# Will this change to a Trainium2 kernel pass its check?

The kernel runs 3 model parts in a row (bertl, mixerl, mpt1b) on the 8 cores of one Trainium2 chip. It is written with Tile and Bass and kept as a source tree under src/, which a build step joins into one file. The check builds it, runs it in the instruction-level simulator with the race detector on, and compares the outputs with a reference. The source before the change passes.

## The change

~~~diff
--- a/src/bertl/attention.py
+++ b/src/bertl/attention.py
@@ -14,49 +14,42 @@
     s.dve.wait(s.pe.mark(nc.tensor.matmul(out, lhsT=a["vecs0"][:], rhs=a["ident"][:22, :22], start=True, stop=True)))
     k.free[7] = s.dve.mark(nc.vector.tensor_copy(out=a["cols0"][:], in_=out))
     s.act.wait(k.free[7])
-def head(k, b):
-    names = [f"x{j}" for j in range(5 * b, 5 * b + 5)] + [f"xT{b}", "ident", "wq", "wk", "wv", "cols0", "v", "bv"]
-    with Section(k, f"head{b}") as s:
-        if b == 0:
-            for j in range(3):
-                inproj.flip_tile(k, j)
-            columns_early(k)
-            run(inproj.queries_keys(k, 0, 0))
-            for j in range(3, 5):
-                inproj.flip_tile(k, j)
-            run(inproj.queries_keys(k, 0, 320))
-            scores.split(k, 0)
-            run(inproj.values(k, 0))
-        else:
-            other = scores.both(k, 0, ((0, 4), (4, 1)))
-            for j in range(5, 10):
-                inproj.flip_tile(k, j, dve=False)
-                run(other, 1)
-            weave(inproj.queries_keys(k, 1, 0), other, 2)
-            weave(inproj.queries_keys(k, 1, 320), other, 2)
-            scores.split(k, 1)
-            weave(inproj.values(k, 1), other, 1)
-            run(other)
-            names += ["part"]
-        _uses(k, s, names + QK + (["nm"] if b else ["vecs0"]), range(4))
 QK = ["q0", "q1", "kk", "k0", "k1"]
-STEP = ["q0", "q1", "k0", "k1", "v"]
-NORM = ["ls", "rec"]
-def block0(k):
-    with Section(k, "block0") as s:
+def head0(k):
+    with Section(k, "head0") as s:
+        for j in range(3):
+            inproj.flip_tile(k, j)
+        columns_early(k)
+        run(inproj.queries_keys(k, 0, 0))
+        for j in range(3, 5):
+            inproj.flip_tile(k, j)
+        run(inproj.queries_keys(k, 0, 320))
+        _uses(k, s, [f"x{j}" for j in range(5)] + ["xT0", "ident", "wq", "wk", "cols0", "vecs0", "q0", "kk"], range(4))
+def head1(k):
+    with Section(k, "head1") as s:
+        scores.split(k, 0)
+        other = scores.both(k, 0, ((0, 4), (4, 1)))
+        for j in range(5, 8):
+            inproj.flip_tile(k, j, dve=False)
+            run(other, 2)
+        weave(inproj.queries_keys(k, 1, 0), other, 2)
+        for j in range(8, 10):
+            inproj.flip_tile(k, j, dve=False)
+            run(other, 2)
+        weave(inproj.queries_keys(k, 1, 320), other, 2)
+        scores.split(k, 1)
+        run(other)
         other = scores.both(k, 1, ((0, 1), (1, 4)))
-        weave(probs.mixed(k, 0, 0, 3, k.a["mixA"], 0), other)
-        weave(probs.mixed(k, 0, 3, 2, k.a["mixA"], 3), other)
+        for b in range(2):
+            weave(inproj.values(k, b), other, 2)
         run(other)
-        _uses(k, s, STEP + NORM + ["kk", "nm", "part", "ident", "mixA"], [2, 3])
-def tile5(k):
-    with Section(k, "tile5") as s:
-        run(probs.mixed(k, 1, 0, 1, k.a["mixA"], 5))
-        _uses(k, s, STEP + NORM + ["mixA"], [2])
-def group_b(k, steps):
-    if k.mix_b is None:
-        k.mix_b = probs.mixed(k, 1, 1, 4, k.a["mixB"], 0)
-    with Section(k, "group_b") as s:
-        run(k.mix_b, steps)
-        _uses(k, s, STEP + ([] if steps else NORM + ["mixB"]), [2])
+        names = [f"x{j}" for j in range(5, 10)] + ["xT0", "xT1", "ident", "wq", "wk", "wv", "cols0", "v", "bv", "nm", "part"]
+        _uses(k, s, names + QK, range(4))
+def mix(k, chunk):
+    if k.mixing is None:
+        k.mixing = probs.pipeline(k)
+    with Section(k, f"mix{chunk}") as s:
+        while next(k.mixing) < chunk:
+            pass
+        _uses(k, s, [], [])
 
--- a/src/bertl/probs.py
+++ b/src/bertl/probs.py
@@ -1,47 +1,63 @@
 from src.common.ctx import ACT, ALU
 LAG = 2
-def mixed(k, b, t0, n, mix, m0):
-    nc, a = k.nc, k.a
+CHUNKS = ((0, 0, 3, "A", 0, 2), (0, 3, 2, "A", 3, 1), (1, 0, 1, "A", 5, 0), (1, 1, 4, "B", 0, 0))
+def score(k, c, r):
+    nc, a, s = k.nc, k.a, k.s
+    b, t0, n = CHUNKS[c][:3]
     w = n * 128
     cols = slice((5 * b + t0) * 128, (5 * b + t0 + n) * 128)
-    steps = []
-    for r in range(5 + LAG):
-        s = k.s
-        if r < 5:
-            i = k.pair_turn = (k.pair_turn + 1) % 2
-            pair = a.pairs[i]
-            keys = slice((5 * b + r) * 128, (5 * b + r + 1) * 128)
-            s.pe.wait(k.free[2 * i], k.row_ready[b])
-            for h in range(2):
-                mm = nc.tensor.matmul(pair[:, h, :w], lhsT=a[f"k{h}"][:, keys], rhs=a[f"q{h}"][:, cols], start=True, stop=True)
-            slot = k.p_turn = (k.p_turn + 1) % 4
-            k.used |= {f"p{slot}", i}
-            s.act.wait(s.pe.mark(mm), k.p_free[slot])
-            e = s.act.mark(nc.scalar.activation(out=a[f"p{slot}"][:, :, :w], in_=pair[:, :, :w], func=ACT.Exp, scale=0.125))
-            k.free[2 * i] = k.free[2 * i + 1] = e
-            steps.append((e, slot))
-        if r >= LAG:
-            e, slot = steps[r - LAG]
-            k.used.add(f"p{slot}")
-            s.pe.wait(e, k.free[4], k.free[5], k.v_ready[b])
-            for h in range(2):
-                lhsT = a["v"][:, 5 * b + r - LAG, 128 * h : 128 * h + 128]
-                mm = nc.tensor.matmul(a.bank(4 + h)[:, :w], lhsT=lhsT, rhs=a[f"p{slot}"][:, h, :w], start=r == LAG, stop=r == 4 + LAG)
-            k.p_free[slot] = s.pe.mark(mm)
-        yield
-    s = k.s
-    s.act.wait(k.p_free[slot])
-    ls, rec = a["ls"][:, :w], a["rec"][:, :w]
-    nc.scalar.activation(out=ls[0:64], in_=a.bank(4)[64:128, :w], func=ACT.Ln)
-    m = s.act.mark(nc.scalar.activation(out=ls[64:128], in_=a.bank(5)[0:64, :w], func=ACT.Ln))
-    s.act.wait(m, k.free[4], k.free[5])
-    e = s.act.mark(nc.scalar.activation(out=rec, in_=ls, func=ACT.Exp, scale=-1.0))
-    s.dve.wait(e)
+    keys = slice((5 * b + r) * 128, (5 * b + r + 1) * 128)
+    i = k.pair_turn = (k.pair_turn + 1) % 2
+    slot = k.p_turn = (k.p_turn + 1) % 4
+    s.pe.wait(k.free[2 * i], k.row_ready[b])
+    for h in range(2):
+        mm = nc.tensor.matmul(a.pairs[i][:, h, :w], lhsT=a[f"k{h}"][:, keys], rhs=a[f"q{h}"][:, cols], start=True, stop=True)
+    s.act.wait(s.pe.mark(mm), k.p_free[slot])
+    e = s.act.mark(nc.scalar.activation(out=a[f"p{slot}"][:, :, :w], in_=a.pairs[i][:, :, :w], func=ACT.Exp, scale=0.125))
+    k.free[2 * i] = k.free[2 * i + 1] = e
+    k.used |= {f"p{slot}", i, "q0", "q1", "k0", "k1"}
+    return e, slot
+def add(k, c, r, e, slot):
+    nc, a, s = k.nc, k.a, k.s
+    b, _, n = CHUNKS[c][:3]
+    w, bank = n * 128, 4 + 2 * (c % 2)
+    s.pe.wait(e, k.free[bank], k.free[bank + 1], k.v_ready[b])
+    for h in range(2):
+        lhsT = a["v"][:, 5 * b + r, 128 * h : 128 * h + 128]
+        mm = nc.tensor.matmul(a.bank(bank + h)[:, :w], lhsT=lhsT, rhs=a[f"p{slot}"][:, h, :w], start=r == 0, stop=r == 4)
+    k.p_free[slot] = k.summed = s.pe.mark(mm)
+    k.used |= {f"p{slot}", bank // 2, "v"}
+def divide(k, c):
+    nc, a, s = k.nc, k.a, k.s
+    _, _, n, group, m0, _ = CHUNKS[c]
+    w, bank = n * 128, 4 + 2 * (c % 2)
+    b0, b1, ls, rec = a.bank(bank)[:, :w], a.bank(bank + 1)[:, :w], a["ls"][:64, :w], a["rec"][:, :w]
+    s.act.wait(k.summed, k.rec_free)
+    s.act.wait(s.act.mark(nc.scalar.activation(out=ls, in_=b0[64:128], func=ACT.Ln)))
+    e = s.act.mark(nc.scalar.activation(out=rec[0:64], in_=ls, func=ACT.Exp, scale=-1.0))
+    s.dve.wait(k.summed, k.rec_free)
+    m = s.dve.mark(nc.vector.reciprocal(out=rec[64:128], in_=b1[0:64]))
     view = "p (j s q) -> p j s q"
-    out = mix[:].rearrange("p s (j q) -> p j s q", q=16)[:, m0 : m0 + n]
-    for h in range(2):
+    out = a["mix" + group][:].rearrange("p s (j q) -> p j s q", q=16)[:, m0 : m0 + n]
+    for h, src, wait in ((1, b1, m), (0, b0, e)):
         hp = slice(64 * h, 64 * h + 64)
-        src = a.bank(4 + h)[hp, :w].rearrange(view, s=8, q=16)
-        k.free[4 + h] = s.dve.mark(nc.vector.tensor_tensor(out=out[hp], in0=src, in1=rec[hp].rearrange(view, s=8, q=16), op=ALU.mult))
-    yield
+        s.dve.wait(wait)
+        i0, i1 = (x[hp].rearrange(view, s=8, q=16) for x in (src, rec))
+        k.free[bank + h] = k.rec_free = s.dve.mark(nc.vector.tensor_tensor(out=out[hp], in0=i0, in1=i1, op=ALU.mult))
+    k.used |= {bank // 2, "ls", "rec", "mix" + group}
+def pipeline(k):
+    steps = [(c, r) for c in range(len(CHUNKS)) for r in range(5)]
+    made, due, done = [], {}, -1
+    for i in range(len(steps) + LAG):
+        if i < len(steps):
+            made.append(score(k, *steps[i]))
+        if i >= LAG:
+            c, r = steps[i - LAG]
+            add(k, c, r, *made[i - LAG])
+            if r == 4:
+                due[i + CHUNKS[c][5]] = c
+        if i in due:
+            done = due[i]
+            divide(k, done)
+        yield done
 
--- a/src/common/ctx.py
+++ b/src/common/ctx.py
@@ -14,5 +14,5 @@
         self.p_free = [None] * 4
         self.used = set()
         self.xt_ready, self.qk_ready, self.v_ready, self.split_ready, self.row_ready = {}, {}, {}, {}, {}
-        self.mix_b = None
+        self.mixing = self.summed = self.rec_free = None
 
--- a/src/schedule.py
+++ b/src/schedule.py
@@ -49,25 +49,23 @@
 def first_link(k):
     a = k.a
     with Link(k, "attention", 4, [a[n][:] for n in ("recvA", "recvB", "allxA0", "allxA1")]) as link:
-        attention.head(k, 0)
-        attention.head(k, 1)
+        attention.head0(k)
+        attention.head1(k)
         rows.residual(k)
         rows.biases(k)
-        attention.block0(k)
-        attention.tile5(k)
+        attention.mix(k, 2)
         link.scatter(a["recvA"][:], a["mixA"][:], "R p S t -> S p R t")
-        attention.group_b(k, 4)
-        rows.out_proj(k, "A")
-        attention.group_b(k, None)
+        attention.mix(k, 3)
         k.nc.scalar.preload_act_table_set("gelu_apprx_tanh_and_others")
         link.scatter(a["recvB"][:], a["mixB"][:], "R p S t -> S p R t")
+        rows.out_proj(k, "A")
+        rows.out_proj(k, "B")
         rows.flip(k, "A")
         for c in range(2):
             link.gather(a[f"allxA{c}"][:], a["x1TA"][:, c], "R p k t -> S p R k t")
 def second_link(k):
     a = k.a
     with Link(k, "tokens", 9, [a["allxB"][:], *(a[f"rp{j}"][:] for j in range(6)), a["ht"][:], a["ot"][:]]) as link:
-        rows.out_proj(k, "B")
         for m in range(4):
             up(k, "wu", "allxA0", "hidA0", m, "bertl")
         rows.flip(k, "B")
~~~

## Review

Nothing has been printed yet beyond the change itself, which rewrites attention.py and probs.py, moves out_proj B into first_link and splits heads differently. What does src/bertl/attention.py hold before the change, above all the helper _uses and the imports?

~~~text
$ cat -n src/bertl/attention.py | sed -n '1,70p'
1	from src.bertl import inproj, probs, scores
2	from src.common.order import run, weave
3	from src.common.section import Section
4	def _uses(k, s, names, pairs):
5	    names = names + [n for n in sorted(k.used, key=str) if isinstance(n, str)]
6	    pairs = sorted({*pairs, *(n for n in k.used if not isinstance(n, str))})
7	    k.used.clear()
8	    for line in (s.pe, s.act, s.dve, s.pool):
9	        if line.n:
10	            s.ends(line.last(), *(k.a[n] for n in names), *(k.a.pairs[i] for i in pairs))
11	def columns_early(k):
12	    nc, a, s = k.nc, k.a, k.s
13	    out = a.bank(7)[:, :22]
14	    s.dve.wait(s.pe.mark(nc.tensor.matmul(out, lhsT=a["vecs0"][:], rhs=a["ident"][:22, :22], start=True, stop=True)))
15	    k.free[7] = s.dve.mark(nc.vector.tensor_copy(out=a["cols0"][:], in_=out))
16	    s.act.wait(k.free[7])
17	def head(k, b):
18	    names = [f"x{j}" for j in range(5 * b, 5 * b + 5)] + [f"xT{b}", "ident", "wq", "wk", "wv", "cols0", "v", "bv"]
19	    with Section(k, f"head{b}") as s:
20	        if b == 0:
21	            for j in range(3):
22	                inproj.flip_tile(k, j)
23	            columns_early(k)
24	            run(inproj.queries_keys(k, 0, 0))
25	            for j in range(3, 5):
26	                inproj.flip_tile(k, j)
27	            run(inproj.queries_keys(k, 0, 320))
28	            scores.split(k, 0)
29	            run(inproj.values(k, 0))
30	        else:
31	            other = scores.both(k, 0, ((0, 4), (4, 1)))
32	            for j in range(5, 10):
33	                inproj.flip_tile(k, j, dve=False)
34	                run(other, 1)
35	            weave(inproj.queries_keys(k, 1, 0), other, 2)
36	            weave(inproj.queries_keys(k, 1, 320), other, 2)
37	            scores.split(k, 1)
38	            weave(inproj.values(k, 1), other, 1)
39	            run(other)
40	            names += ["part"]
41	        _uses(k, s, names + QK + (["nm"] if b else ["vecs0"]), range(4))
42	QK = ["q0", "q1", "kk", "k0", "k1"]
43	STEP = ["q0", "q1", "k0", "k1", "v"]
44	NORM = ["ls", "rec"]
45	def block0(k):
46	    with Section(k, "block0") as s:
47	        other = scores.both(k, 1, ((0, 1), (1, 4)))
48	        weave(probs.mixed(k, 0, 0, 3, k.a["mixA"], 0), other)
49	        weave(probs.mixed(k, 0, 3, 2, k.a["mixA"], 3), other)
50	        run(other)
51	        _uses(k, s, STEP + NORM + ["kk", "nm", "part", "ident", "mixA"], [2, 3])
52	def tile5(k):
53	    with Section(k, "tile5") as s:
54	        run(probs.mixed(k, 1, 0, 1, k.a["mixA"], 5))
55	        _uses(k, s, STEP + NORM + ["mixA"], [2])
56	def group_b(k, steps):
57	    if k.mix_b is None:
58	        k.mix_b = probs.mixed(k, 1, 1, 4, k.a["mixB"], 0)
59	    with Section(k, "group_b") as s:
60	        run(k.mix_b, steps)
61	        _uses(k, s, STEP + ([] if steps else NORM + ["mixB"]), [2])
~~~

Lines 4 to 10 show that _uses ends the listed tiles and bank pairs at line.last() of each engine line whose n is not 0, together with those in k.used, and line 1 shows the imports inproj, probs and scores. How does src/schedule.py order the sections, links and row functions?

~~~text
$ cat -n src/schedule.py | sed -n '1,80p'
1	from src.bertl import attention, rows
2	from src.bertl import config as bertl
3	from src.bertl import loads as bertl_loads
4	from src.bertl import plan as bertl_plan
5	from src.common import consts, mlp, plan, stream
6	from src.common.arena import Arena, plan_of
7	from src.common.ctx import BF, Ctx
8	from src.common.exchange import Link
9	from src.common.section import Sems
10	from src.mixerl import channels, tokens
11	from src.mixerl import config as mixerl
12	from src.mixerl import loads as mixerl_loads
13	from src.mixerl import plan as mixerl_plan
14	from src.mpt1b import loads as mpt1b_loads
15	from src.mpt1b import plan as mpt1b_plan
16	from src.mpt1b import rows as mpt1b_rows
17	from src.mpt1b.config import LAG, PIECES
18	def run(tc, ins, outs):
19	    k = Ctx(tc, ins, outs)
20	    k.a = Arena(tc.nc, plan_of([plan.PLAN, bertl_plan.PLAN, mixerl_plan.PLAN, mpt1b_plan.PLAN]))
21	    k.sems, k.stream = Sems(tc), stream.Stream(k)
22	    k.every = [tc.nc.dram_tensor(f"every{i}", list(o.shape), BF) for i, o in enumerate(outs[:2])]
23	    k.pieces = [tc.nc.dram_tensor(f"piece{i}", [128, 512], BF) for i in range(len(PIECES))]
24	    with tc.manual_schedule():
25	        tc.nc.scalar.preload_act_table_set("natural_log_exp_and_others")
26	        consts.matrices(k)
27	        bertl_loads.head(k)
28	        k.pid = tc.nc.sync.partition_id()
29	        bertl_loads.own_rows(k)
30	        k.stream.use(stream.BODY)
31	        bertl_loads.rest(k)
32	        bertl_loads.vectors(k, "vecs1", mixerl.VECS)
33	        mixerl_loads.weights(k)
34	        first_link(k)
35	        second_link(k)
36	        third_link(k)
37	        fourth_link(k)
38	def up(k, w, x, hid, m, layer):
39	    cols, col = ("cols0", bertl.COL["b_up"]) if layer == "bertl" else ("cols1", mixerl.COL["b_c0up"])
40	    mlp.up(k, k.a[w], k.a[x], k.a[hid], m, k.a[cols], col)
41	def send_part(k, link, dst, src):
42	    link.scatter(k.a[dst][:], k.a[src][:], "R (S q) n -> S (R q) n", S=8)
43	def rows_out(k, link, i, first, last, src):
44	    dst = k.every[i][128 * first : 128 * last, :].rearrange("(j r q) c -> j r q c", r=8, q=16)
45	    link.gather(dst, src, "R (j q) c -> S j R q c", q=16)
46	def copy_out(k, i, tiles):
47	    for j in tiles:
48	        k.nc.sync.dma_start(out=k.outs[i][128 * j : 128 * j + 128, :], in_=k.every[i][128 * j : 128 * j + 128, :])
49	def first_link(k):
50	    a = k.a
51	    with Link(k, "attention", 4, [a[n][:] for n in ("recvA", "recvB", "allxA0", "allxA1")]) as link:
52	        attention.head(k, 0)
53	        attention.head(k, 1)
54	        rows.residual(k)
55	        rows.biases(k)
56	        attention.block0(k)
57	        attention.tile5(k)
58	        link.scatter(a["recvA"][:], a["mixA"][:], "R p S t -> S p R t")
59	        attention.group_b(k, 4)
60	        rows.out_proj(k, "A")
61	        attention.group_b(k, None)
62	        k.nc.scalar.preload_act_table_set("gelu_apprx_tanh_and_others")
63	        link.scatter(a["recvB"][:], a["mixB"][:], "R p S t -> S p R t")
64	        rows.flip(k, "A")
65	        for c in range(2):
66	            link.gather(a[f"allxA{c}"][:], a["x1TA"][:, c], "R p k t -> S p R k t")
67	def second_link(k):
68	    a = k.a
69	    with Link(k, "tokens", 9, [a["allxB"][:], *(a[f"rp{j}"][:] for j in range(6)), a["ht"][:], a["ot"][:]]) as link:
70	        rows.out_proj(k, "B")
71	        for m in range(4):
72	            up(k, "wu", "allxA0", "hidA0", m, "bertl")
73	        rows.flip(k, "B")
74	        link.gather(a["allxB"][:], a["x1TB"][:], "R p k t -> S p R k t")
75	        consts.columns(k, "vecs1", "cols1", 5)
76	        rows.keep(k, "A")
77	        for j in range(3):
78	            mlp.down(k, a["wd"], a["hidA0"], j, a[f"part{j}"])
79	            send_part(k, link, f"rp{j}", f"part{j}")
80	        for m in range(4):
~~~

The attention.py lines showed where _uses reads and clears k.used but not how a section orders its instructions against tiles. What do Section and its method ends do in src/common/section.py, and what does a mark or wait mean there?

~~~text
$ cat -n src/common/section.py | sed -n '1,80p'
1	class Line:
2	    def __init__(self, section, eng, sem):
3	        self.section, self.eng, self.sem, self.n, self.seen = section, eng, sem, 0, {}
4	    def mark(self, inst):
5	        inst.then_inc(self.sem, 1)
6	        self.n += 1
7	        return self, self.n
8	    def wait(self, *marks):
9	        for m in marks:
10	            if m is not None and m[0].section is self.section and self.seen.get(m[0], 0) < m[1]:
11	                self.eng.wait_ge(m[0].sem, m[1])
12	                self.seen[m[0]] = m[1]
13	    def last(self):
14	        return (self, self.n) if self.n else None
15	class Sems:
16	    def __init__(self, tc):
17	        names = ("pe", "act", "dve", "pool")
18	        self.sets = [{n: tc.alloc_semaphore(f"{n}_{i}") for n in names} for i in range(3)]
19	        self.turn = 0
20	    def take(self):
21	        self.turn += 1
22	        return self.sets[self.turn % len(self.sets)]
23	class Section:
24	    def __init__(self, k, name):
25	        self.k, self.name = k, name
26	    def __enter__(self):
27	        nc, sems = self.k.nc, self.k.sems.take()
28	        self.pe = Line(self, nc.tensor, sems["pe"])
29	        self.act = Line(self, nc.scalar, sems["act"])
30	        self.dve = Line(self, nc.vector, sems["dve"])
31	        self.pool = Line(self, nc.gpsimd, sems["pool"])
32	        self.done = {}
33	        self.k.s = self
34	        self.guard = self.k.tc.tile_critical(name=self.name, done=self.done)
35	        self.guard.__enter__()
36	        return self
37	    def ends(self, mark, *tensors):
38	        if mark[0].section is self:
39	            self.done.setdefault((mark[0].sem, mark[1]), []).extend(t[:] for t in tensors)
40	    def __exit__(self, *exc):
41	        if exc[0] is None:
42	            for line in (self.pe, self.act, self.dve, self.pool):
43	                if line.n:
44	                    self.done.setdefault((line.sem, line.n), [])
45	        return self.guard.__exit__(*exc)
~~~

The section.py lines 8 to 12 show that a wait on a mark of another section is dropped, so these waits order nothing across sections. Where does src/bertl/plan.py place mixA, mixB, ls, rec, the p slots, v, xT0 and the exchange buffers, and which of them share bytes?

~~~text
$ cat -n src/bertl/plan.py | sed -n '1,80p'
1	from src.common.ctx import BF, F32
2	PLAN = {
3	    "part": (4384, (128, 10, 2, 2), F32, 0, 1),
4	    "bv": (4544, (128, 128), BF, 0, 0),
5	    "wo": (34816, (128, 8, 1024), BF, 0, 1),
6	    "hi": (34816, (96, 1024), BF, 2, 3),
7	    "lo": (36864, (96, 1024), BF, 2, 3),
8	    "hidB": (38912, (128, 4, 4, 128), BF, 3, 4),
9	    "wu": (51200, (128, 8, 512), BF, 0, 3),
10	    "wd": (59392, (128, 4, 1024), BF, 0, 4),
11	    "recvA": (86016, (128, 8, 96), BF, 0, 1),
12	    "recvB": (87552, (128, 8, 64), BF, 0, 1),
13	    "y0B": (86016, (64, 1024), BF, 4, 4),
14	    "allxA0": (88576, (128, 8, 8, 48), BF, 0, 2),
15	    "allxA1": (94720, (128, 8, 8, 48), BF, 0, 2),
16	    "allxB": (100864, (128, 8, 8, 64), BF, 1, 3),
17	    "xT0": (129536, (128, 8, 640), BF, 0, 0),
18	    "xT1": (139776, (128, 8, 640), BF, 0, 0),
19	    "s": (133632, (128, 1024), F32, 1, 2),
20	    "t": (137728, (128, 1024), F32, 1, 4),
21	    "s2": (141824, (128, 1024), F32, 1, 4),
22	    "x1TA": (145920, (128, 2, 8, 48), BF, 1, 1),
23	    "t2": (145920, (128, 1024), F32, 2, 4),
24	    "wq": (150016, (128, 8, 128), BF, 0, 0),
25	    "wk": (152064, (128, 8, 128), BF, 0, 0),
26	    "wv": (154112, (128, 8, 128), BF, 0, 0),
27	    "q0": (156160, (128, 1280), BF, 0, 1),
28	    "q1": (158720, (128, 1280), BF, 0, 1),
29	    "kk": (161280, (128, 1280), BF, 0, 1),
30	    "k0": (163840, (128, 1280), BF, 0, 1),
31	    "k1": (166400, (128, 1280), BF, 0, 1),
32	    "v": (168960, (128, 10, 256), BF, 0, 1),
33	    "nm": (174080, (128, 10, 128), BF, 0, 1),
34	    "mixA": (176640, (128, 8, 96), BF, 0, 1),
35	    "mixB": (178176, (128, 8, 64), BF, 0, 1),
36	    "xbA": (183808, (96, 1024), F32, 0, 1),
37	    "xbB": (187904, (64, 1024), F32, 0, 1),
38	    "xoA": (192000, (96, 1024), BF, 0, 0),
39	    "xoB": (194048, (64, 1024), BF, 0, 0),
40	    "nrmB": (192000, (64, 1024), BF, 1, 2),
41	    "nrmA": (196096, (96, 1024), BF, 1, 1),
42	    "r_bab": (198144, (96, 1024), F32, 0, 2),
43	    "x1TB": (202240, (128, 8, 64), BF, 2, 2),
44	    "hidA0": (203264, (128, 4, 3, 128), BF, 2, 2),
45	    "hidA1": (206336, (128, 4, 3, 128), BF, 2, 2),
46	    "y0A": (209408, (96, 1024), BF, 2, 4),
47	}
48	for _i, _n in enumerate(("bo", "ga", "ba", "gm", "bm", "bd")):
49	    PLAN["r_" + _n] = (67584 + 2048 * _i, (96, 1024), BF, 0, 4 if _n in ("gm", "bm") else 2)
50	for _i in range(4):
51	    PLAN[f"p{_i}"] = (109056 + 2048 * _i, (128, 2, 512), BF, 1, 1)
52	PLAN["ls"] = (117248, (128, 512), F32, 1, 1)
53	PLAN["rec"] = (119296, (128, 512), F32, 1, 1)
54	for _j in range(10):
55	    PLAN[f"x{_j}"] = (109056 + 2048 * _j, (128, 1024), BF, 0, 0)
56	for _j in range(6):
57	    PLAN[f"part{_j}"] = (109056 + 2048 * _j, (128, 1024), BF, 2, 3)
58	    PLAN[f"rp{_j}"] = (121344 + 2048 * _j, (128, 1024), BF, 1, 3)
59	for _j in range(4):
60	    PLAN[f"part{6 + _j}"] = (43008 + 2048 * _j, (128, 1024), BF, 3, 4)
61	    PLAN[f"rp{6 + _j}"] = (100864 + 2048 * _j, (128, 1024), BF, 4, 4)
~~~

The old order ran residual and biases between the heads and block0, and out_proj A between two parts of group_b. What do those functions in src/bertl/rows.py read and write, and with which tiles, banks and engines?

~~~text
$ cat -n src/bertl/rows.py | sed -n '1,80p'
1	from src.bertl.config import COL, EPS, GROUPS
2	from src.common import norms
3	from src.common.ctx import ALU
4	from src.common.flip import flip_rows
5	from src.common.section import Section
6	S = {"A": ("s", "t", 0, 3), "B": ("s2", "t2", 1, 2)}
7	def residual(k):
8	    a = k.a
9	    with Section(k, "residual") as s:
10	        for n in "AB":
11	            rows = GROUPS[n][1]
12	            m = s.pool.mark(k.nc.gpsimd.tensor_tensor(out=a["xb" + n][:], in0=a["xo" + n][:], in1=a["r_bo"][:rows], op=ALU.add))
13	        s.ends(m, a["xbA"], a["xbB"], a["xoA"], a["xoB"], a["r_bo"])
14	def biases(k):
15	    a = k.a
16	    with Section(k, "biases") as s:
17	        m = s.pool.mark(k.nc.gpsimd.tensor_tensor(out=a["r_bab"][:], in0=a["r_ba"][:], in1=a["r_bd"][:], op=ALU.add))
18	        s.ends(m, a["r_bab"], a["r_ba"], a["r_bd"])
19	def out_proj(k, g):
20	    nc, a = k.nc, k.a
21	    rows = GROUPS[g][1]
22	    sn, _, i, pair = S[g]
23	    with Section(k, "out_proj" + g) as s:
24	        marks = []
25	        for n in range(2):
26	            c, bank = slice(n * 512, (n + 1) * 512), a.pairs[pair][:rows, n, :]
27	            for r in range(8):
28	                mm = nc.tensor.matmul(bank, lhsT=a["recv" + g][:, r, :], rhs=a["wo"][:, r, c], start=r == 0, stop=r == 7)
29	            full = s.pe.mark(mm)
30	            s.dve.wait(full)
31	            m = s.dve.mark(nc.vector.tensor_tensor(out=a[sn][:rows, c], in0=bank, in1=a["xb" + g][:, c], op=ALU.add))
32	            marks.append(norms.half_stats(k, a[f"ln{i}"], n, a[sn][:rows, c], m))
33	        mean, r, m = norms.rstd(k, a[f"ln{i}"], rows, EPS, *marks)
34	        for n in range(2):
35	            c = slice(n * 512, (n + 1) * 512)
36	            m = norms.center(k, s.dve, a["nrm" + g][:, c], a[sn][:rows, c], mean, r, m)
37	        s.ends(full, a["recv" + g], a["wo"])
38	        s.ends(m, a.pairs[pair], a["xb" + g], a[sn], a[f"ln{i}"], a["nrm" + g])
39	def flip(k, g):
40	    a = k.a
41	    rows, pair = GROUPS[g][1], S[g][3]
42	    x1T = a["x1T" + g]
43	    out = (lambda f: x1T[:, :, f, :]) if g == "A" else (lambda f: x1T[:, f, :])
44	    with Section(k, "flip" + g) as s:
45	        marks = flip_rows(k, a["nrm" + g][:], rows, pair, out, a["cols0"], COL["g_a"], COL["b_a"])
46	        for m in marks:
47	            s.ends(m, x1T, a.pairs[pair], a["cols0"])
48	        s.ends(s.pe.last(), a["nrm" + g], a["ident"])
49	def keep(k, g):
50	    a = k.a
51	    rows = GROUPS[g][1]
52	    sn, tn, i, _ = S[g]
53	    mean, r = a[f"ln{i}"][:rows, 12:13], a[f"ln{i}"][:rows, 16:17]
54	    x, t = a[sn][:rows], a[tn][:rows]
55	    with Section(k, "keep" + g) as s:
56	        m = norms.affine(k, s.dve, x, t, x, mean, r, a["r_ga"][:rows], a["r_bab"][:rows])
57	        if g == "A":
58	            s.act.wait(m)
59	            hi = s.act.mark(k.nc.scalar.copy(out=a["hi"][:], in_=x))
60	            s.dve.wait(hi)
61	            m = s.dve.mark(k.nc.vector.tensor_tensor(out=a["lo"][:], in0=x, in1=a["hi"][:], op=ALU.subtract))
62	            s.ends(m, a["hi"], a["lo"])
63	        s.ends(m, a[sn], a[tn], a[f"ln{i}"], a["r_ga"], a["r_bab"])
64	def add_up(k, g, js, residual=False):
65	    nc, a = k.nc, k.a
66	    tiles, rows = GROUPS[g]
67	    pair = S[g][3]
68	    first = [] if g == "B" else [(a["ident"][:rows, :rows], "hi"), (a["ident"][:rows, :rows], "lo")]
69	    parts = (first if residual else []) + [(a["sel" + g][:, j - tiles[0], :], f"rp{j}") for j in js]
70	    with Section(k, "add_up" + g) as s:
71	        for n in range(2):
72	            c, bank = slice(n * 512, (n + 1) * 512), a.pairs[pair][:rows, n, :]
73	            for lhsT, src in parts:
74	                start = src == ("hi" if g == "A" else f"rp{tiles[0]}")
75	                mm = nc.tensor.matmul(bank, lhsT=lhsT, rhs=a[src][:, c], start=start, stop=src == f"rp{tiles[-1]}")
76	        m = s.pe.mark(mm)
77	        s.ends(m, a.pairs[pair], *(a[src] for _, src in parts))
78	        if js:
79	            s.ends(m, a["sel" + g])
80	        if residual:
~~~

The first_link lines give scatter and gather on a Link that takes a count of 4 and a list of four buffers. How does src/common/exchange.py order the sends, receives and semaphores, and does the count depend on the order of calls?

~~~text
$ cat -n src/common/exchange.py | sed -n '1,80p'
1	from src.common import layout
2	class Link:
3	    def __init__(self, k, name, sends, outs):
4	        self.k, self.name, self.n = k, name, 0
5	        self.guard = k.tc.collective(replica_groups=layout.GROUPS, shared_outs=outs, sems=sends)
6	    def __enter__(self):
7	        self.cc = self.guard.__enter__()
8	        self.k.link = self
9	        return self
10	    def __exit__(self, *exc):
11	        assert exc[0] or self.n == len(self.cc.sems), (self.name, self.n)
12	        return self.guard.__exit__(*exc)
13	    def _send(self, out, in_, **word):
14	        sem = self.cc.sems[self.n]
15	        self.n += 1
16	        inc = self.cc.remote_dma_broadcast_einops(out, in_, remote_sem=sem, **word)
17	        self.cc.wait_inc(sem, inc, acquire=[out])
18	    def scatter(self, out, in_, pattern, **sizes):
19	        self._send(out, in_, rearrange=pattern, sizes=sizes or None)
20	    def gather(self, out, in_, pattern, **sizes):
21	        self._send(out, in_, repeat=pattern, sizes=sizes or None)
~~~

The lines printed of plan.py show x0 to x3 sharing bytes with p0 to p3, x4 with ls and x5 with rec, so mix2 may overwrite tiles that head0 or head1 still read. The lines of section.py show three semaphore sets taken in turn, so sections n and n+3 share semaphores. What do the docs state on tile_critical, the done list and clearing of the semaphores between sections?

~~~text
$ grep -rnE 'tile_critical|done=|manual_schedule|collective\(|wait_inc' docs
(library or docs, not printed)
~~~

The grep in docs pointed to programming-models/02-tile.md lines 118 to 184 for critical sections with done=. Which later instruction waits for a tile listed under done=, and what ends a section's use of a reused semaphore?

~~~text
$ cat -n docs/trainium-docs/programming-models/02-tile.md | sed -n '114,192p'
(library or docs, not printed)
~~~

By the docs page, with done= Tile adds the waits that an instruction inside a section needs behind previous work on its tensors, and the count of a listed semaphore runs on up to the close of the context. Accesses to tensors that alloc_sbuf_tensor_at placed on shared bytes under different names are ordered too, though not between the instructions of one body. The moved out_proj uses norms code at rows.py lines 32 to 36. Do half_stats, rstd and center in src/common/norms.py use the activation engine or a table that the earlier gelu preload changes?

~~~text
$ cat -n src/common/norms.py | sed -n '1,30p'
1	from src.common.ctx import ALU, I32
2	NEG_GUESS = float(0x5F3759DF - (1 << 22) - (1 << 31))
3	def half_stats(k, ln, h, src, *after):
4	    s = k.s
5	    s.dve.wait(*after)
6	    return s.dve.mark(k.nc.vector.bn_stats(out=ln[: src.shape[0], 6 * h : 6 * h + 6], in_=src))
7	def rstd(k, ln, rows, eps, *after):
8	    s, v = k.s, k.nc.vector
9	    mean, var, half, t, y = (ln[:rows, i : i + 1] for i in range(12, 17))
10	    s.dve.wait(*after)
11	    s.dve.wait(s.dve.mark(v.bn_aggr(out=ln[:rows, 12:14], in_=ln[:rows, 0:12].rearrange("p (c s) -> p c s", s=6))))
12	    s.dve.wait(s.dve.mark(v.tensor_scalar(out=half, in0=var, scalar1=0.5, scalar2=eps / 2, op0=ALU.mult, op1=ALU.add)))
13	    m = s.dve.mark(v.tensor_scalar(out=y.bitcast(I32), in0=half.bitcast(I32), scalar1=-0.5, scalar2=NEG_GUESS, op0=ALU.mult, op1=ALU.add))
14	    for _ in range(3):
15	        s.dve.wait(m)
16	        s.dve.wait(s.dve.mark(v.tensor_scalar(out=t, in0=y, scalar1=y, scalar2=half, op0=ALU.mult, op1=ALU.mult)))
17	        m = s.dve.mark(v.scalar_tensor_tensor(out=y, in0=t, scalar=-1.5, in1=y, op0=ALU.add, op1=ALU.mult))
18	    return mean, y, m
19	def center(k, line, out, src, mean, r, *after):
20	    line.wait(*after)
21	    return line.mark(line.eng.tensor_scalar(out=out, in0=src, scalar1=mean, scalar2=r, op0=ALU.subtract, op1=ALU.mult))
22	def affine(k, line, out, t, src, mean, r, gain, bias, *after):
23	    line.wait(*after)
24	    m = line.mark(line.eng.scalar_tensor_tensor(out=t, in0=src, scalar=mean, in1=gain, op0=ALU.subtract, op1=ALU.mult))
25	    line.wait(m)
26	    return line.mark(line.eng.scalar_tensor_tensor(out=out, in0=t, scalar=r, in1=bias, op0=ALU.mult, op1=ALU.add))
~~~

norms.py lines 3 to 26 take no activation engine in the functions out_proj calls. The change adds a DVE reciprocal that reads PSUM partitions 0 to 63 and writes SBUF partitions 64 to 127. The docs lines read do not speak of partition shifts on the vector engine. What do the docs say of reciprocal and of input and output partition starts on the vector engine?

~~~text
$ grep -rnE 'reciprocal|partition (start|shift|offset)|start(s|ing)? (at )?partition|quadrant' docs/trainium-docs/engines
(library or docs, not printed)
~~~

The docs grep pointed to 02b-vector-engine-microarch.md lines 510 to 525 for the routing of partitions by channel count. May a vector instruction over 64 channels read partitions 0 to 63 and write partitions 64 to 127, as the new reciprocal does?

~~~text
$ cat -n docs/trainium-docs/engines/02b-vector-engine-microarch.md | sed -n '506,530p'
(library or docs, not printed)
~~~

The 02b lines allow 33 to 64 channels to write partitions 64 to 127; the simulator's arithmetic for reciprocal stays unread. The remaining question is whether the changed kernel passes the check, given hazards weighed over sections, aliases, PSUM banks, semaphores and order.

## Verdict

1. The change regroups the heads, moves the values of block 0 and the maxima of block 1 into head1, pipelines the probabilities over mix2 and mix3 and moves out_proj B into first_link.
2. Section edges: section.py line 10 drops marks of another section. With done=, Tile holds later code that depends on what a body did with a listed tile until the listed value is reached, and _uses lists each engine's last mark, also for the p slots written in mix2 and read in mix3.
3. Banks: chunks alternate between banks 4, 5 and 6, 7. Chunk 2's adds start at step 12 after divide(0) at step 8; chunk 3's start at step 17 after divide(1) at step 12. Chunk 2's adds wait on k.free within mix2; chunk 3's lie in mix3, where the marks of mix2 are dropped and the done list holds the order.
4. Slots: within one section score at i+4 waits for p_free, set by add at i+2; for the scores at steps 17 and 18 that mark lies in mix2 and is dropped, and the done list holds the order. k.summed at a divide is that chunk's last add or a later PE mark. Within mix2 the writes of ls and rec wait on rec_free, the last multiply; divide(3) lies in mix3, where the done list takes over.
5. Aliases: p, ls and rec lie on x0 to x5. The heads list x tiles, and Tile orders accesses to such aliases at the edges of a section if alloc_sbuf_tensor_at placed them under different names. out_proj B writes phase 1 tiles s2 and nrmB, over xT1 and xoA of phase 0.
6. Semaphores and links: Tile counts the listed semaphores across sections, and the sends of first_link keep their order.
7. out_proj's norms code uses DVE, so the earlier table preload does not touch it.
8. The main risk is the reciprocal from partitions 0 to 63 to 64 to 127: the 64-channel routing allows it. Its simulator arithmetic was not read, and stays open at low weight.

Forecast: passes.

## The check

~~~text
tile_stack_bertl_mixerl_mpt1b.py: 31 modules, 1129 lines
Relative error of output 0 in the simulator: 3.112e-03
Relative error of output 1 in the simulator: 4.531e-03
Relative error of output 2 in the simulator: 5.287e-03
1 passed
~~~

## What the pass rests on

The check printed 1 passed with relative errors of 3.112e-03, 4.531e-03 and 5.287e-03, which answers the question of whether the kernel passes, but not why. Chunks 0 and 2 share banks 4 and 5 inside mix2. Does the wait on k.free in add alone keep chunk 2's first matmul behind the vector reads of divide(0)?

In add, the PE wait on k.free[bank] and k.free[bank + 1] holds the first matmul of chunk 2, step 12, behind the two DVE multiplies of divide(0), step 8, which read banks 4 and 5. Both lie in section mix2, and Tile adds no waits between the instructions of one body. The marks of exps and earlier matmuls come from ACT and PE and do not cover those multiplies. Without the wait, a PE write and a DVE read of the same PSUM bytes are unordered, so the race detector should likely report it.

~~~diff
--- a/src/bertl/probs.py
+++ b/src/bertl/probs.py
@@ -21,7 +21,7 @@
     nc, a, s = k.nc, k.a, k.s
     b, _, n = CHUNKS[c][:3]
     w, bank = n * 128, 4 + 2 * (c % 2)
-    s.pe.wait(e, k.free[bank], k.free[bank + 1], k.v_ready[b])
+    s.pe.wait(e, k.v_ready[b])
     for h in range(2):
         lhsT = a["v"][:, 5 * b + r, 128 * h : 128 * h + 128]
         mm = nc.tensor.matmul(a.bank(bank + h)[:, :w], lhsT=lhsT, rhs=a[f"p{slot}"][:, h, :w], start=r == 0, stop=r == 4)
~~~

Data race: the race detector likely raises RaceCondition on pair2 (bank 4 or 5) between a PE matmul of add at chunk 2 and a DVE multiply or reciprocal of divide(0) in section mix2.

~~~text
tile_stack_bertl_mixerl_mpt1b.py: 31 modules, 1129 lines
E   concourse.bass_interp.WorkerRaceCondition: Worker process crashed during simulation: 1 (exit code 1), 2 (exit code 1), 3 (exit code 1), 4 (exit code 1), 5 (exit code 1), 6 (exit code 1), 7 (exit code 1), 8 (exit code 1)
E   Worker 1 raised bass_rust.PsumBankConflict: PSUM bank conflict (core 0): DVE READ(pair2) and the earlier PE WRITE(pair2) both use PSUM bank 5, partitions 0-31, and nothing orders them: the earlier instruction is PE instruction #323 and engine DVE is only synchronized with PE instructions through #307. Two engines may not access one 2048-byte PSUM bank within the same 32-partition quadrant at the same time, reads included and whether or not their bytes overlap (here partitions 0-127 on PE and 0-63 on DVE): the bank is one single-ported RAM per partition and the hardware does not arbitrate. On trn2 the NEFF runs to completion and NRT reports TRAINIUM_NC_ERROR_TYPE_PSUM_COLLISION (NRT_EXEC_COMPLETED_WITH_ERR, code 1004), a colliding read can return corrupted data and a colliding Activation or DVE write is mostly dropped; measured for every pairing of a PE write, an Activation read or write and a DVE read or write in one block, clean across quadrants and across banks. Order the two with a semaphore wait, or put them on different banks. (neuron-cc's scheduler fences such pairs, in a p
E   Prior Instruction I-1005 :  PE Matmult out=[dt.float32@pair2_set+512:[[1024, 128], [1, 128]]] in=[dt.bfloat16@timed_kernel/p3_918_set+512:[[1024, 128], [1, 128]], dt.bfloat16@timed_kernel/v_108_set+1408:[[2560, 128], [1, 128]]] start_tensor_calc=True stop_tensor_calc=False tile_size=(128, 128) tile_position=(0, 0)  update:S[pe_0]++1 layer=timed_kernel
E   Current Instruction I-972 : DVE Reciprocal wait:S[pe_0]>=50 out=[dt.float32@timed_kernel/rec_966_set+32768:[[512, 64], [1, 384]]] in=[dt.float32@pair2_set+512:[[1024, 64], [1, 384]]]  update:S[dve_0]++1 layer=timed_kernel
E   Prior WRITE AP: PhysicalAccessPattern(ap=[[1024, 128], [1, 128]], offset=512, dtype=dt.float32, dynamic_ap_info=None, memref='pair2', memsetref='pair2_set', shape_register=None, bass_ap=None)
E   Current READ AP: PhysicalAccessPattern(ap=[[1024, 64], [1, 384]], offset=512, dtype=dt.float32, dynamic_ap_info=None, memref='pair2', memsetref='pair2_set', shape_register=None, bass_ap=None)
E   Prior Instruction Traceback:
E     File "test_sim_stack_bertl_mixerl_mpt1b.py", line 1161, in test_tile_stack_bertl_mixerl_mpt1b
E       _rtest()
E     File "test_sim_stack_bertl_mixerl_mpt1b.py", line 867, in test_tile_stack_bertl_mixerl_mpt1b
E       _ret = tile_stack_bertl_mixerl_mpt1b_kernel(tc, ins, outs)
E     File "src/main.py:6, in tile_stack_bertl_mixerl_mpt1b_kernel
E       schedule__run(tc, ins, outs)
E     File "src/schedule.py:34, in schedule__run
E       schedule__first_link(k)
E     File "src/schedule.py:56, in schedule__first_link
E       bertl_attention__mix(k, 2)
E     File "src/bertl/attention.py:52, in bertl_attention__mix
E       while next(k.mixing) < chunk:
E     File "src/bertl/probs.py:56, in bertl_probs__pipeline
E       bertl_probs__add(k, c, r, *made[i - bertl_probs__LAG])
E     File "src/bertl/probs.py:27, in bertl_probs__add
E       mm = nc.tensor.matmul(a.bank(bank + h)[:, :w], lhsT=lhsT, rhs=a[f"p{slot}"][:, h, :w], start=r == 0, stop=r == 4)
E   Current Instruction Traceback:
E     File "test_sim_stack_bertl_mixerl_mpt1b.py", line 1161, in test_tile_stack_bertl_mixerl_mpt1b
E       _rtest()
E     File "test_sim_stack_bertl_mixerl_mpt1b.py", line 867, in test_tile_stack_bertl_mixerl_mpt1b
E       _ret = tile_stack_bertl_mixerl_mpt1b_kernel(tc, ins, outs)
E     File "src/main.py:6, in tile_stack_bertl_mixerl_mpt1b_kernel
E       schedule__run(tc, ins, outs)
E     File "src/schedule.py:34, in schedule__run
E       schedule__first_link(k)
E     File "src/schedule.py:56, in schedule__first_link
E       bertl_attention__mix(k, 2)
E     File "src/bertl/attention.py:52, in bertl_attention__mix
E       while next(k.mixing) < chunk:
E     File "src/bertl/probs.py:61, in bertl_probs__pipeline
E       bertl_probs__divide(k, done)
E     File "src/bertl/probs.py:39, in bertl_probs__divide
E       m = s.dve.mark(nc.vector.reciprocal(out=rec[64:128], in_=b1[0:64]))
E   (The other workers' errors are in this exception's `raised`, and on stderr.)
1 failed
~~~

## Why

Within section mix2, chunks 0 and 2 both accumulate in banks 4 and 5 (pair2). In src/bertl/probs.py, add makes PE wait on k.free of both banks: before chunk 2's first matmul these are the marks of divide(0)'s two DVE multiplies, which come after its reciprocal on DVE. With only the wait on k.free removed, the passing kernel failed with PsumBankConflict: nothing ordered chunk 2's first matmul into bank 5 and divide(0)'s reciprocal, which reads that bank. The runs do not isolate the other guards, such as p_free, rec_free and the done lists.

Where two chunks accumulated in the same PSUM banks within one section, the versions in which PE waited for the DVE multiplies that read the first chunk's banks passed, and the version without that wait failed.

Read before the verdict: src/bertl/attention.py:1-70, src/schedule.py:1-80, src/common/section.py:1-80, src/bertl/plan.py:1-80, src/bertl/rows.py:1-80, src/common/exchange.py:1-80, docs/trainium-docs/programming-models/02-tile.md:114-192, src/common/norms.py:1-30, docs/trainium-docs/engines/02b-vector-engine-microarch.md:506-530.
